# Will this change to a Trainium2 kernel pass its check?

The kernel runs 3 model parts in a row (qwen306, citri, f5) on the 8 cores of one Trainium2 chip. It is written with Tile and Bass and kept as a source tree under src/, which a build step joins into one file. The check builds it, runs it in the instruction-level simulator with the race detector on, and compares the outputs with a reference. The source before the change passes.

## The change

~~~diff
--- a/src/citri/gate.py
+++ b/src/citri/gate.py
@@ -5,11 +5,13 @@
 from src.citri.config import COLS, CT, POSITIONS, WARM
 from src.citri.halo import blank_outside
 ALU, ACT, AX = mybir.AluOpType, mybir.ActivationFunctionType, mybir.AxisListType
-def gate(k, b):
+def gate(k, b, fill):
     nc, q, t, c, ar = k.nc, k.q, k.t, k.consts, k.arena
     n = COLS[b]
     with Section(k, f"citri_gate{b}") as s:
         total = m = s.dve(nc.vector.tensor_reduce(out=t["pool"][:], in_=t["parts"][:].rearrange("p r f -> p f r"), axis=AX.X, op=ALU.add))
+        s.sp.need(m)
+        k.stream.pump(s, fill)
         s.dve.need(m)
         m = s.dve(nc.vector.scalar_tensor_tensor(out=t["pool16"][:], in0=t["pool"][:], scalar=1.0 / POSITIONS, in1=c.span(f"b_down{b}"), op0=ALU.mult, op1=ALU.add))
         half = s.dve(nc.vector.tensor_scalar(out=t["lsh"][:, b, :], in0=c.span(f"ls{b}"), scalar1=0.5, scalar2=None, op0=ALU.mult))
--- a/src/common/arena.py
+++ b/src/common/arena.py
@@ -1,9 +1,9 @@
 from concourse import mybir
 BF16, F32 = mybir.dt.bfloat16, mybir.dt.float32
 P = 128
-RING = 128 * 1024
+RING = 126 * 1024
 KEEP = RING
-WORK = KEEP + 6144
+WORK = KEEP + 8192
 TOTAL = 207 * 1024
 class Arena:
     def __init__(self, nc, stack):
@@ -21,8 +21,8 @@
         t = self.nc.alloc_sbuf_tensor_at(name, list(shape), dtype, offset=self.base + offset)
         self.placed[name] = t
         return t
-    def plan(self, table, prefix):
-        return {n: self.at(f"{prefix}_{n}", shape, dtype, WORK + off) for n, (off, shape, dtype) in table.items()}
+    def plan(self, table, prefix, base=WORK):
+        return {n: self.at(f"{prefix}_{n}", shape, dtype, base + off) for n, (off, shape, dtype) in table.items()}
     def bank(self, i):
         return self.psum[i // 2][:, (i % 2) * 512 : (i % 2 + 1) * 512]
     def bank16(self, i):
--- /dev/null
+++ b/src/common/attend.py
@@ -0,0 +1,77 @@
+from src.common.softmax import RowStats, exp_rows, normalize
+class Attention:
+    def __init__(self, k, s, keys, tensors, stats, scores, collect):
+        self.k, self.s, self.keys = k, s, keys
+        self.prob, self.probT, self.v, self.stat = (tensors[n] for n in ("prob", "probT", "V", "stat"))
+        self.emit, self.collect = scores, collect
+        self.rows = RowStats(self.stat[:, stats:], 2 * len(keys))
+        self.score, self.exp, self.norm, self.turned, self.back, self.mixed, self.out = ({} for _ in range(7))
+        self.last_back = None
+    def p(self, u):
+        return self.prob[:, u // 2 % 2, u % 2, 0 : 128 * self.keys[u // 2]]
+    def scores(self, u):
+        self.s.pe.need(self.exp.get(u - 3))
+        self.score[u] = self.s.pe(self.emit(u, self.k.arena.psum[u % 3]))
+    def softmax(self, u):
+        pair = self.k.arena.psum[u % 3][:, 0 : 128 * self.keys[u // 2]]
+        self.exp[u] = exp_rows(self.k, self.s, self.rows, u, pair, self.p(u), self.score[u], self.turned.get(u // 2 - 2))
+    def turn(self, t, b):
+        s, bank = self.s, self.k.arena.bank16(6)
+        s.pe.need(self.norm[t], self.last_back)
+        for kt in range(b, min(b + 4, self.keys[t])):
+            for h in range(2):
+                at = 256 * (kt - b) + 128 * h
+                m = self.k.nc.tensor.transpose(bank[:, at : at + 128], self.prob[:, t % 2, h, 128 * kt : 128 * kt + 128], self.k.consts.ident[:])
+        self.turned[t] = s.pe(m)
+    def bring(self, t, b):
+        nc, s = self.k.nc, self.s
+        on_dve = b == 0 and t % 2 == 1
+        mover = s.dve if on_dve else s.act
+        mover.need(self.turned[t], self.mixed.get(t - 2))
+        end = min(b + 4, self.keys[t])
+        dst, src = self.probT[:, t % 2, 256 * b : 256 * end], self.k.arena.bank16(6)[:, 0 : 256 * (end - b)]
+        self.last_back = mover(nc.vector.tensor_copy(dst, src) if on_dve else nc.scalar.copy(dst, src))
+        self.back.setdefault(t, []).append(self.last_back)
+    def values(self, t):
+        s, acc = self.s, self.k.arena.bank(7)[:, 0:256]
+        s.pe.need(*self.back[t], self.out.get(t - 1))
+        for kt in range(self.keys[t]):
+            m = self.k.nc.tensor.matmul(acc, self.v[:, kt, :], self.probT[:, t % 2, 256 * kt : 256 * kt + 256], start=kt == 0, stop=kt == self.keys[t] - 1)
+        self.mixed[t] = s.pe(m)
+        s.act.need(self.mixed[t])
+        self.out[t] = self.collect(t, acc)
+    def tail(self, t, step):
+        if step == 0:
+            self.norm[t] = normalize(self.k, self.s, self.rows, 2 * t, [self.p(2 * t), self.p(2 * t + 1)], [self.exp[2 * t], self.exp[2 * t + 1]])
+            self.turn(t, 0)
+        elif step == 1:
+            self.bring(t, 0)
+            if t:
+                self.values(t - 1)
+            if self.keys[t] > 4:
+                self.turn(t, 4)
+        elif self.keys[t] > 4:
+            self.bring(t, 4)
+    def run(self):
+        n = len(self.keys)
+        self.scores(0)
+        for u in range(2 * n):
+            if u + 1 < 2 * n:
+                self.scores(u + 1)
+            self.softmax(u)
+            t = u // 2
+            if u % 2 == 0 and t > 1:
+                self.tail(t - 2, 2)
+            if t:
+                self.tail(t - 1, u % 2)
+        self.tail(n - 2, 2)
+        for step in range(3):
+            self.tail(n - 1, step)
+        self.values(n - 1)
+        ar, last = self.k.arena, n - 1
+        self.s.ends_at(self.turned[last], self.prob, self.k.consts.ident)
+        self.s.ends_at(self.mixed[last], self.probT, self.v)
+        self.s.ends_at(self.norm[last], self.stat)
+        self.s.ends_at(self.exp[2 * n - 1], ar.psum[0], ar.psum[1], ar.psum[2])
+        self.s.ends_at(self.out[last], ar.psum[3])
+
--- a/src/f5/attention.py
+++ b/src/f5/attention.py
@@ -1,6 +1,6 @@
 from concourse import mybir
+from src.common.attend import Attention
 from src.common.order import Section
-from src.common.softmax import RowStats, exp_rows, normalize
 from src.common.warm import warm
 from src.f5.config import KT, QT, SCALE, SHIFT_A, WARM, source
 from src.f5.norm import modulated
@@ -42,7 +42,8 @@
     s.pe.need(biased[2])
     for i in range(QT):
         m = nc.tensor.transpose(ar.bank16(5)[:, 128 * i : 128 * i + 128], f["qb"][:, 2, 128 * i : 128 * i + 128], c.ident[:])
-    s.act.need(s.pe(m))
+    turned = s.pe(m)
+    s.act.need(turned)
     v = s.act(nc.scalar.copy(f["V"][:].rearrange("p i n -> p (i n)"), ar.bank16(5)[:, 0:512]))
     k.stream.free(s, "fqkv", last)
     s.ends_at(last, f["hA"])
@@ -50,44 +51,20 @@
     s.ends_at(out[1], f["t1"], f["t2"], f["turn"], f["cosT"], f["sinT"], f["bk8"], c.cols[2])
     return out[1], v
 def attention(k):
-    nc, f, c, ar = k.nc, k.f, k.consts, k.arena
-    st = RowStats(f["stat"][:], 8)
+    nc, f = k.nc, k.f
     with Section(k, "f5_attention") as s:
-        qk, v = qkv(k, s)
-        read, norm, turned, back, mixed, out = {}, {}, {}, {}, {}, {}
-        for t in range(QT + 2):
-            if t < QT:
-                for h in range(2):
-                    u = 2 * t + h
-                    bank = ar.bank(2 * (t % 2) + h)
-                    s.pe.need(qk, v, read.get(u - 4))
-                    m = s.pe(nc.tensor.matmul(bank, f["qkT"][64 * h : 64 * h + 64, 0, 128 * t : 128 * t + 128], f["qkT"][64 * h : 64 * h + 64, 1, :], start=True, stop=True))
-                    read[u] = exp_rows(k, s, st, u, bank, f["prob"][:, t % 2, h, :], m, turned.get(t - 2))
-            if 1 <= t <= QT:
-                i = t - 1
-                bank = ar.bank16(4 + i % 2)
-                norm[i] = normalize(k, s, st, 2 * i, [f["prob"][:, i % 2, h, :] for h in range(2)], [read[2 * i], read[2 * i + 1]])
-                s.pe.need(norm[i], back.get(i - 2))
-                for kt in range(QT):
-                    for h in range(2):
-                        m = nc.tensor.transpose(bank[:, 256 * kt + 128 * h : 256 * kt + 128 * h + 128], f["prob"][:, i % 2, h, 128 * kt : 128 * kt + 128], c.ident[:])
-                turned[i] = s.pe(m)
-                s.dve.need(turned[i], mixed.get(i - 2))
-                back[i] = s.dve(nc.vector.tensor_copy(f["probT"][:, i % 2, :], bank))
-            if t >= 2:
-                i = t - 2
-                acc = ar.bank(6 + i % 2)[:, 0:256]
-                s.pe.need(back[i], out.get(i - 2))
-                for kt in range(QT):
-                    m = nc.tensor.matmul(acc, f["V"][:, kt, :], f["probT"][:, i % 2, 256 * kt : 256 * kt + 256], start=kt == 0, stop=kt == QT - 1)
-                mixed[i] = s.pe(m)
-                s.act.need(mixed[i])
-                for h in range(2):
-                    dst = f["mS"][64 * h : 64 * h + 64, 2 * i : 2 * i + 2, :].rearrange("p s t -> p (s t)")
-                    out[i] = s.act(nc.scalar.copy(dst, acc[64 * h : 64 * h + 64, 128 * h : 128 * h + 128]))
-        s.ends_at(turned[3], f["prob"], f["qkT"], c.ident)
-        s.ends_at(mixed[3], f["probT"], f["V"], ar.psum[2])
-        s.ends_at(norm[3], f["stat"])
-        s.ends_at(out[3], f["mS"], ar.psum[3])
-        s.ends_at(read[7], ar.psum[0], ar.psum[1])
+        ready = qkv(k, s)
+        def scores(u, pair):
+            i, h = u // 2, 64 * (u % 2)
+            s.pe.need(*ready)
+            return nc.tensor.matmul(pair[:, 0:512], f["qkT"][h : h + 64, 0, 128 * i : 128 * i + 128], f["qkT"][h : h + 64, 1, :], start=True, stop=True)
+        def collect(t, acc):
+            for h in (0, 64):
+                dst = f["mS"][h : h + 64, 2 * t : 2 * t + 2, :].rearrange("p s t -> p (s t)")
+                m = s.act(nc.scalar.copy(dst, acc[h : h + 64, 2 * h : 2 * h + 128]))
+            return m
+        a = Attention(k, s, [QT] * QT, f, 0, scores, collect)
+        a.run()
+        s.ends_at(a.score[7], f["qkT"])
+        s.ends_at(a.out[3], f["mS"])
 
--- a/src/f5/plan.py
+++ b/src/f5/plan.py
@@ -1,11 +1,13 @@
 from src.common.arena import BF16, F32, P
+KEPT = {
+    "turn": (5504, [P, P], BF16),
+    "cosT": (6144, [P, 512], BF16),
+    "sinT": (7168, [P, 512], BF16),
+}
 TABLE = {
     "cnat": (74240, [P, 2, 4, 32], BF16),
-    "c32": (54272, [32, 2, 512], BF16),
-    "cosT": (56320, [P, 512], BF16),
-    "sinT": (57344, [P, 512], BF16),
-    "turn": (58368, [P, P], BF16),
-    "spread": (58624, [32, P], BF16),
+    "c32": (66048, [32, 2, 512], BF16),
+    "spread": (68096, [32, P], BF16),
     "th": (58880, [P, 8], F32),
     "sc16": (58912, [P, 8], BF16),
     "modS": (58944, [P, 6], F32),
--- a/src/f5/setup.py
+++ b/src/f5/setup.py
@@ -38,7 +38,6 @@
 def own_part(k):
     nc, f, c, ar = k.nc, k.f, k.consts, k.arena
     with Section(k, "f5_setup") as s:
-        tables(k, s)
         cond = c.span("f5_cond")
         m = s.act(nc.scalar.activation(f["th"][:], cond, ACT.Tanh, scale=0.5))
         s.dve.need(m)
--- a/src/qwen306/attention.py
+++ b/src/qwen306/attention.py
@@ -1,6 +1,6 @@
+from src.common.attend import Attention
 from src.common.order import Section
-from src.common.softmax import RowStats, exp_rows, normalize
-from src.qwen306.config import A_TILES, B_TILES, TILES
+from src.qwen306.config import A_TILES, B_TILES
 ORDER = [*A_TILES, *B_TILES]
 def place_of(q, i):
     if i in A_TILES:
@@ -8,85 +8,21 @@
         return q["mixS"][:, 0, j : j + 2, :, :], 2
     j = 16 * B_TILES.index(i)
     return q["mixS"][:, 1, :, :, j : j + 16], 8
-class Attention:
-    def __init__(self, k, s):
-        self.k, self.s, self.rows = k, s, RowStats(k.q["stat"][:, 64:112], 16)
-        self.score, self.exp, self.norm, self.turned, self.back, self.mixed, self.out = ({} for _ in range(7))
-        self.last_back = None
-    def scores(self, u):
-        nc, q, c, s = self.k.nc, self.k.q, self.k.consts, self.s
-        i, h, pair = ORDER[u // 2], u % 2, self.k.arena.psum[u % 3]
-        n = 128 * (i + 1)
-        s.pe.need(self.exp.get(u - 3))
-        for c0 in range(0, n, 512):
-            c1 = min(c0 + 512, n)
-            nc.tensor.matmul(pair[:, c0:c1], q["qkT"][:, h, 128 * i : 128 * i + 128], q["qkT"][:, 2, c0:c1], start=True, stop=c1 < n)
-        self.score[u] = s.pe(nc.tensor.matmul(pair[:, n - 128 : n], c.ident[:], c.mask[:], start=False, stop=True))
-    def softmax(self, u):
-        n = 128 * (ORDER[u // 2] + 1)
-        p = self.k.q["prob"][:, u // 2 % 2, u % 2, 0:n]
-        self.exp[u] = exp_rows(self.k, self.s, self.rows, u, self.k.arena.psum[u % 3][:, 0:n], p, self.score[u], self.turned.get(u // 2 - 2))
-    def turn(self, t, b):
-        q, s, bank = self.k.q, self.s, self.k.arena.bank16(6)
-        s.pe.need(self.norm[t], self.last_back)
-        for kt in range(b, min(b + 4, ORDER[t] + 1)):
-            for h in range(2):
-                m = self.k.nc.tensor.transpose(bank[:, 256 * (kt - b) + 128 * h : 256 * (kt - b) + 128 * h + 128], q["prob"][:, t % 2, h, 128 * kt : 128 * kt + 128], self.k.consts.ident[:])
-        self.turned[t] = s.pe(m)
-    def bring(self, t, b):
-        nc, q, s = self.k.nc, self.k.q, self.s
-        on_dve = b == 0 and t % 2 == 1
-        mover = s.dve if on_dve else s.act
-        mover.need(self.turned[t], self.mixed.get(t - 2))
-        end = min(b + 4, ORDER[t] + 1)
-        dst, src = q["probT"][:, t % 2, 256 * b : 256 * end], self.k.arena.bank16(6)[:, 0 : 256 * (end - b)]
-        self.last_back = mover(nc.vector.tensor_copy(dst, src) if on_dve else nc.scalar.copy(dst, src))
-        self.back.setdefault(t, []).append(self.last_back)
-    def values(self, t):
-        k, nc, q, s = self.k, self.k.nc, self.k.q, self.s
-        i, acc = ORDER[t], k.arena.bank(7)[:, 0:256]
-        s.pe.need(*self.back[t], self.out.get(t - 1))
-        for kt in range(i + 1):
-            m = nc.tensor.matmul(acc, q["V"][:, kt, :], q["probT"][:, t % 2, 256 * kt : 256 * kt + 256], start=kt == 0, stop=kt == i)
-        self.mixed[t] = s.pe(m)
-        s.act.need(self.mixed[t])
-        dst, ns = place_of(q, i)
-        self.out[t] = s.act(nc.scalar.copy(dst, acc.rearrange("p (h s t) -> p s h t", h=2, s=ns)))
-    def tail(self, t, step):
-        n = ORDER[t] + 1
-        if step == 0:
-            p = [self.k.q["prob"][:, t % 2, h, 0 : 128 * n] for h in range(2)]
-            self.norm[t] = normalize(self.k, self.s, self.rows, 2 * t, p, [self.exp[2 * t], self.exp[2 * t + 1]])
-            self.turn(t, 0)
-        elif step == 1:
-            self.bring(t, 0)
-            if t:
-                self.values(t - 1)
-            if n > 4:
-                self.turn(t, 4)
-        elif n > 4:
-            self.bring(t, 4)
 def attention(k):
-    q, c, ar = k.q, k.consts, k.arena
+    nc, q, c = k.nc, k.q, k.consts
     with Section(k, "qwen_attention") as s:
-        a = Attention(k, s)
-        a.scores(0)
-        for u in range(2 * TILES):
-            if u + 1 < 2 * TILES:
-                a.scores(u + 1)
-            a.softmax(u)
-            t = u // 2
-            if u % 2 == 0 and t > 1:
-                a.tail(t - 2, 2)
-            if t:
-                a.tail(t - 1, u % 2)
-        a.tail(TILES - 2, 2)
-        for step in range(3):
-            a.tail(TILES - 1, step)
-        a.values(TILES - 1)
-        s.ends_at(a.turned[7], q["prob"], q["qkT"], c.ident, c.mask)
-        s.ends_at(a.mixed[7], q["probT"], q["V"])
-        s.ends_at(a.norm[7], q["stat"])
-        s.ends_at(a.exp[15], ar.psum[0], ar.psum[1], ar.psum[2])
-        s.ends_at(a.out[7], q["mixS"], ar.psum[3])
+        def scores(u, pair):
+            i, h = ORDER[u // 2], u % 2
+            n = 128 * (i + 1)
+            for c0 in range(0, n, 512):
+                c1 = min(c0 + 512, n)
+                nc.tensor.matmul(pair[:, c0:c1], q["qkT"][:, h, 128 * i : 128 * i + 128], q["qkT"][:, 2, c0:c1], start=True, stop=c1 < n)
+            return nc.tensor.matmul(pair[:, n - 128 : n], c.ident[:], c.mask[:], start=False, stop=True)
+        def collect(t, acc):
+            dst, ns = place_of(q, ORDER[t])
+            return s.act(nc.scalar.copy(dst, acc.rearrange("p (h s t) -> p s h t", h=2, s=ns)))
+        a = Attention(k, s, [i + 1 for i in ORDER], q, 64, scores, collect)
+        a.run()
+        s.ends_at(a.score[15], q["qkT"], c.mask)
+        s.ends_at(a.out[7], q["mixS"])
 
--- a/src/qwen306/start.py
+++ b/src/qwen306/start.py
@@ -1,6 +1,6 @@
 from concourse import mybir
 from src.common.order import Section
-from src.f5.setup import load as f5_load
+from src.f5.setup import load as f5_load, tables as f5_tables
 ALU = mybir.AluOpType
 def start(k):
     nc, ins, q, c = k.nc, k.ins, k.q, k.consts
@@ -36,6 +36,7 @@
     with Section(k, "turn_vectors") as s:
         for page in (1, 2):
             k.consts.turn_rows(s, page, 5 + page - 1, ())
+        f5_tables(k, s)
 def vectors(k):
     ins, c = k.ins, k.consts
     with Section(k, "vectors") as s:
--- a/src/schedule.py
+++ b/src/schedule.py
@@ -2,6 +2,7 @@
 from src.citri import halo
 from src.citri import plan as cplan
 from src.citri.mix import mix
+from src.common.arena import KEEP
 from src.common.exchange import exchange
 from src.f5 import attention as f5_attention
 from src.f5 import mlp as f5_mlp
@@ -14,7 +15,7 @@
 from src.qwen306.qkv import qkv
 from src.qwen306.start import start, turn_vectors, vectors
 def plans(k):
-    k.q, k.t, k.f = k.arena.plan(qplan.TABLE, "q"), k.arena.plan(cplan.TABLE, "c"), k.arena.plan(fplan.TABLE, "f")
+    k.q, k.t, k.f = k.arena.plan(qplan.TABLE, "q"), k.arena.plan(cplan.TABLE, "c"), k.arena.plan(fplan.TABLE, "f") | k.arena.plan(fplan.KEPT, "f", KEEP)
     for loads in (qplan.loads, cplan.loads, fplan.loads):
         k.stream.plan(loads(k.ins))
 def run(k):
@@ -44,14 +45,12 @@
         halo.gather(k, x)
 def citri(k):
     mix(k, 0, "fup0")
+    modulation(k)
+    citri_gate.gate(k, 0, "fdown0")
     qmlp.collect(k)
-    citri_gate.gate(k, 0)
-    k.stream.fill("fdown0")
-    mix(k, 1, "fdown1")
-    modulation(k)
+    mix(k, 1, None)
+    citri_gate.gate(k, 1, "fdown3")
     qmlp.store(k)
-    citri_gate.gate(k, 1)
-    k.stream.fill("fdown3")
 def f5(k):
     f = k.f
     with exchange(k, f["hA"][:]) as x:
~~~

## Review

The diff moves turn, cosT and sinT of f5 into a KEPT table based at KEEP, and moves c32 and spread to offsets 66048 and 68096 of WORK. This look reads src/f5/plan.py: which tiles of the f5 table lie at those offsets, and what are the sizes of the rest?

~~~text
$ cat -n src/f5/plan.py | sed -n '1,60p'
1	from src.common.arena import BF16, F32, P
2	TABLE = {
3	    "cnat": (74240, [P, 2, 4, 32], BF16),
4	    "c32": (54272, [32, 2, 512], BF16),
5	    "cosT": (56320, [P, 512], BF16),
6	    "sinT": (57344, [P, 512], BF16),
7	    "turn": (58368, [P, P], BF16),
8	    "spread": (58624, [32, P], BF16),
9	    "th": (58880, [P, 8], F32),
10	    "sc16": (58912, [P, 8], BF16),
11	    "modS": (58944, [P, 6], F32),
12	    "mod": (58976, [P, 48], F32),
13	    "mod1": (59168, [P, 16], F32),
14	    "mb": (59232, [P, 16], F32),
15	    "bk8": (59296, [P, 1], F32),
16	    "rs": (59328, [P, 1], F32),
17	    "xb": (0, [P, 8, 64], F32),
18	    "cen": (2048, [P, 8, 64], F32),
19	    "nrm": (4096, [P, 8, 64], F32),
20	    "sq": (6144, [P, 8, 64], BF16),
21	    "hS": (7168, [P, 8, 64], BF16),
22	    "hA": (8192, [P, 8, 8, 64], BF16),
23	    "qb": (16384, [P, 3, 512], BF16),
24	    "t1": (59392, [P, 2, 512], BF16),
25	    "t2": (61440, [P, 2, 512], BF16),
26	    "qkT": (63488, [P, 2, 512], BF16),
27	    "V": (65536, [P, 4, 128], BF16),
28	    "diag": (66560, [P, 64], F32),
29	    "dg": (70912, [P, 64], F32),
30	    "prob": (40960, [P, 2, 2, 512], BF16),
31	    "probT": (45056, [P, 2, 1024], BF16),
32	    "stat": (49152, [P, 32], F32),
33	    "mS": (49280, [P, 8, 64], BF16),
34	    "mA": (50304, [P, 8, 64], BF16),
35	    "x2": (51328, [P, 8, 64], F32),
36	    "h2": (66816, [P, 8, 64], BF16),
37	    "hid": (67840, [P, 16, 64], BF16),
38	    "y2T": (69888, [P, 8, 64], BF16),
39	    "y2n": (19456, [64, 1024], BF16),
40	    "y2all": (24416, [64, 8, 1024], BF16),
41	}
42	def loads(ins):
43	    def cut(k, a=0, b=None):
44	        return lambda t: t[:].rearrange("p (k n) -> p k n", k=k)[:, :, a:b]
45	    def rows(w):
46	        return w.rearrange("(k p) n -> p k n", p=P)
47	    out = [(f"fmod{j}", 3072, [(cut(8), rows(ins["f5_w_mod"][:, 384 * j : 384 * (j + 1)]))]) for j in range(2)]
48	    out.append(("fqkv", 3072, [(cut(8, 128 * j, 128 * (j + 1)), rows(ins[f"f5_w_{n}"])) for j, n in enumerate("qkv")]))
49	    out += [(f"fwo{j}", 4096, [(cut(4), rows(ins["f5_w_o"][512 * j : 512 * (j + 1), :]))]) for j in range(2)]
50	    out += [(f"fup{j}", 4096, [(cut(8), rows(ins["f5_w_up"][:, 512 * j : 512 * (j + 1)]))]) for j in range(4)]
51	    out += [(f"fdown{j}", 4096, [(cut(4), rows(ins["f5_w_down"][512 * j : 512 * (j + 1), :]))]) for j in range(4)]
52	    return out
~~~

The plan shows c32 at its new offset spanning 66048 to 68096 and overlapping V, diag, h2 and hid of f5, and KEPT leaving bytes 0 to 5504 of KEEP to others. This look, from the arena hunk of the diff, asks: who places tensors at KEEP or reads RING, and who calls the f5 tables and c32, cosT, sinT, turn and spread?

~~~text
$ grep -rnE 'KEEP|RING|\bkeep\b|tables\(|"c32"|"cosT"|"sinT"|"turn"|"spread"|"cnat"|f5_load|\.plan\(' src
src/schedule.py:17:    k.q, k.t, k.f = k.arena.plan(qplan.TABLE, "q"), k.arena.plan(cplan.TABLE, "c"), k.arena.plan(fplan.TABLE, "f")
src/schedule.py:19:        k.stream.plan(loads(k.ins))
src/qwen306/start.py:3:from src.f5.setup import load as f5_load
src/qwen306/start.py:45:        f5_load(k, s)
src/qwen306/mlp.py:72:            def keep(b, mark):
src/qwen306/mlp.py:75:            last = down(k, s, q["hidP"], prod, 2, keep)
src/qwen306/qkv.py:16:def tables(k, s):
src/qwen306/qkv.py:72:                tab = tables(k, s)
src/common/arena.py:4:RING = 128 * 1024
src/common/arena.py:5:KEEP = RING
src/common/arena.py:6:WORK = KEEP + 6144
src/common/arena.py:14:        self.warm = self.at("warm", [P, 512], BF16, KEEP + 4480)
src/common/stream.py:1:from src.common.arena import BF16, P, RING
src/common/stream.py:16:            if self.head + 2 * cols > RING:
src/common/consts.py:2:from src.common.arena import BF16, F32, KEEP, P
src/common/consts.py:8:        self.ident = at("ident", [P, P], BF16, KEEP)
src/common/consts.py:9:        self.ones = at("ones", [P, P], BF16, KEEP + 256)
src/common/consts.py:10:        self.mask = at("mask", [P, P], BF16, KEEP + 512)
src/common/consts.py:11:        self.rows = [at(f"rows{i}", [P, P], BF16, KEEP + 768 + 256 * i) for i in range(3)]
src/common/consts.py:12:        self.cols = [at(f"cols{i}", [P, P], F32, KEEP + 1536 + 512 * i) for i in range(3)]
src/common/consts.py:13:        self.eps6 = at("eps6", [P, 1], F32, KEEP + 3072)
src/common/consts.py:14:        self.minus_half = at("minus_half", [P, 1], F32, KEEP + 3104)
src/common/consts.py:15:        self.ident32 = at("ident32", [P, P], F32, KEEP + 3200)
src/common/consts.py:16:        self.ones32 = at("ones32", [P, P], F32, KEEP + 3712)
src/common/consts.py:17:        self.cols16 = at("cols16", [P, P], BF16, KEEP + 4224)
src/f5/setup.py:8:        m = s.dma(k.loads[14], k.f["cnat"][:, j], k.ins[n].rearrange("(i p) f -> p i f", p=128))
src/f5/setup.py:9:    s.ends_at(m, k.f["cnat"])
src/f5/setup.py:10:def tables(k, s):
src/f5/setup.py:12:    a = s.pool(nc.gpsimd.memset(f["turn"][:], 0.0))
src/f5/setup.py:13:    b = s.pool(nc.gpsimd.memset(f["spread"][:], 0.0))
src/f5/setup.py:16:        half = f["turn"][:].rearrange("p (i e) -> p i e", e=2)[:, :, odd]
src/f5/setup.py:18:    wide = f["spread"][:].rearrange("p (h i e) -> p h i e", h=2, e=2)
src/f5/setup.py:22:            m = nc.tensor.transpose(ar.bank16(7)[0:32, 512 * j + 128 * i : 512 * j + 128 * i + 128], f["cnat"][:, j, i, :], c.ident[:])
src/f5/setup.py:24:    m = s.dve(nc.vector.tensor_copy(f["c32"][:].rearrange("p j n -> p (j n)"), ar.bank16(7)[0:32, :]))
src/f5/setup.py:26:    for j, n in enumerate(("cosT", "sinT")):
src/f5/setup.py:27:        m = s.pe(nc.tensor.matmul(ar.bank(7), f["spread"][:], f["c32"][:, j, :], start=True, stop=True))
src/f5/setup.py:31:    s.ends_at(turn, f["turn"])
src/f5/setup.py:32:    s.ends_at(m, f["spread"], f["cnat"], f["c32"], f["cosT"], f["sinT"], ar.psum[3], c.ident)
src/f5/setup.py:41:        tables(k, s)
src/f5/plan.py:3:    "cnat": (74240, [P, 2, 4, 32], BF16),
(49 lines in all)
~~~

The listing, cut short at its limit, places consts at KEEP up to cols16 at 4224, and warm (1024 bytes) from 4480 to 5504, where turn now starts; stream.py line 16 reads RING. This look asks: how do fill, pump and free count, which semaphores order ring reuse, and what does the smaller RING alter?

~~~text
$ cat -n src/common/stream.py | sed -n '1,75p'
1	from src.common.arena import BF16, P, RING
2	from src.common.order import Section
3	SEMS = 24
4	class Item:
5	    def __init__(self, name, cols, parts):
6	        self.name, self.cols, self.parts = name, cols, parts
7	        self.at = self.t = self.sem = self.mark = self.section = self.freed = None
8	class Stream:
9	    def __init__(self, kit):
10	        self.kit = kit
11	        self.sems = [kit.tc.alloc_semaphore(f"ring{i}") for i in range(SEMS)]
12	        self.items, self.order, self.issued, self.head = {}, [], 0, 0
13	    def plan(self, loads):
14	        for name, cols, parts in loads:
15	            self.items[name] = item = Item(name, cols, parts)
16	            if self.head + 2 * cols > RING:
17	                self.head = 0
18	            item.at, item.sem = self.head, self.sems[len(self.order) % SEMS]
19	            item.t = self.kit.arena.at(f"w_{name}", [P, cols], BF16, item.at)
20	            self.head += (2 * cols + 31) // 32 * 32
21	            self.order.append(item)
22	    def overwritten(self, item):
23	        end = item.at + 2 * item.cols
24	        return [o for o in self.order[: self.order.index(item)] if o.at < end and item.at < o.at + 2 * o.cols]
25	    def fill(self, last, *after):
26	        with Section(self.kit, f"stream_{last}") as s:
27	            self.pump(s, last)
28	    def pump(self, s, last, engines=()):
29	        while self.issued < len(self.order):
30	            item = self.order[self.issued]
31	            self.issued += 1
32	            for before in self.overwritten(item):
33	                assert before.freed, f"{item.name} would overwrite {before.name}, still in use"
34	                if before.freed[0] is s:
35	                    s.sp.need(before.freed[1])
36	            for j, (view, src) in enumerate(item.parts):
37	                item.mark = s.dma(item.sem, view(item.t), src, engines[j] if engines else None)
38	            item.section = s
39	            s.ends_at(item.mark, item.t)
40	            if item.name == last:
41	                return item
42	    def use(self, s, name):
43	        item = self.items[name]
44	        assert item.section is not None, f"{name} is not loaded yet"
45	        return item, (item.mark if item.section is s else None)
46	    def free(self, s, name, mark):
47	        self.items[name].freed = (s, mark)
48	        s.ends_at(mark, self.items[name].t)
~~~

Stream.plan gives items fixed places in the ring; Stream.pump issues their loads in that order, asserts that overwritten items were freed, and adds a wait itself only for a free in the same section; with last set to None it would issue the rest of the order. The diff calls mix(k, 1, None). This look asks: does mix pass its third argument to pump or fill?

~~~text
$ cat -n src/citri/mix.py | sed -n '1,70p'
1	from concourse import mybir
2	from src.common.exchange import exchange
3	from src.common.norm import spread_rstd
4	from src.common.order import Section
5	from src.common.warm import warm
6	from src.citri.config import A_AT, B_AT, C, COLS, CT, EPS, HT, TAPS, WARM
7	from src.citri.halo import own_columns
8	ALU, ACT, AX = mybir.AluOpType, mybir.ActivationFunctionType, mybir.AxisListType
9	BACK = 1024.0 / C
10	def diagonals(k, s, b, part):
11	    for i in range(10 * part, 10 * part + 10):
12	        m = s.dve(k.nc.vector.tensor_scalar(out=k.t[f"dg{b}"][:, i, :], in0=k.consts.ident[:], scalar1=k.consts.col(f"taps{b}", i), scalar2=None, op0=ALU.mult))
13	    s.ends_at(m, k.t[f"dg{b}"], k.consts.cols[1], k.consts.ident)
14	def mix(k, b, fill):
15	    t = k.t
16	    with exchange(k, t["parts"][:]) as x:
17	        block(k, b, fill)
18	        x.all_gather(t["parts"][:], t["part"][:], "R p f -> S p R f")
19	def block(k, b, fill):
20	    nc, t, c, ar = k.nc, k.t, k.consts, k.arena
21	    n, xc, dg = COLS[b], k.t[f"xc{b}"], k.t[f"dg{b}"]
22	    cols = lambda name: t[name][:, :, 0:n]
23	    part3 = lambda bank: bank[:, 0 : 3 * n].rearrange("p (k n) -> p k n", k=3)
24	    tap = c.where[f"taps{b}"][1]
25	    with Section(k, f"citri_mix{b}") as s:
26	        if b == 0:
27	            own = own_columns(k, s)
28	            warm(k, s, WARM["halo"], 4)
29	            s.pe.need(own)
30	            s.sp.need(own)
31	            k.stream.pump(s, fill)
32	        u = []
33	        for i in range(CT):
34	            acc = part3(ar.bank(i // 3))[:, i % 3, :]
35	            for j in range(TAPS):
36	                m = nc.tensor.matmul(acc, dg[:, j * CT + i, :], xc[:, i, j : j + n], start=j == 0, stop=j == TAPS - 1)
37	            if i % 3 == 2:
38	                s.act.need(s.pe(m))
39	                u.append(s.act(nc.scalar.copy(cols("uf")[:, i - 2 : i + 1, :], part3(ar.bank(i // 3)))))
40	        mean = ar.bank(2)[:, 0:n]
41	        for i in range(CT):
42	            for j in range(TAPS):
43	                col = c.cols16[:, tap + j * CT + i : tap + j * CT + i + 1].to_broadcast([128, 128])
44	                m = nc.tensor.matmul(mean, col, xc[:, i, j : j + n], start=i + j == 0, stop=i == CT - 1 and j == TAPS - 1)
45	        conv = s.pe(m)
46	        warm(k, s, WARM["square"], 4)
47	        s.dve.need(conv, *u)
48	        m = s.dve(nc.vector.tensor_scalar(out=t["nrm"][:, 0, 0:n], in0=mean, scalar1=1.0 / C, scalar2=None, op0=ALU.mult))
49	        s.dve.need(m)
50	        cen, sq = [], []
51	        for g in range(2):
52	            x = cols("uf")[:, 3 * g : 3 * g + 3, :]
53	            cen.append(s.dve(nc.vector.tensor_tensor(out=cols("cen")[:, 3 * g : 3 * g + 3, :], in0=x, in1=t["nrm"][:, 0:1, 0:n].to_broadcast([128, 3, n]), op=ALU.subtract)))
54	            s.act.need(cen[g])
55	            sq.append(s.act(nc.scalar.activation(cols("sq")[:, 3 * g : 3 * g + 3, :], cols("cen")[:, 3 * g : 3 * g + 3, :], ACT.Square)))
56	        wide, spread = spread_rstd(k, s, [t["sq"][:, i, 0:n] for i in range(CT)], [sq[i // 3] for i in range(CT)], n, BACK, EPS, 3, t["rs"], t["diag"], WARM["power"], 4)
57	        warm(k, s, WARM["norm"], 4)
58	        s.dve.need(spread, cen[1])
59	        m = s.dve(nc.vector.tensor_tensor(out=cols("nrm"), in0=cols("cen"), in1=wide.unsqueeze(1).to_broadcast([128, CT, n]), op=ALU.mult))
60	        s.ends_at(m, ar.psum[1])
61	        s.dve.need(m)
62	        s.act.need(m)
63	        h = []
64	        for i in range(CT):
65	            x, out, gain, bias = t["nrm"][:, i, 0:n], t["h"][:, i, 0:n], c.col(f"g_a{b}", i), c.col(f"b_a{b}", i)
66	            if i % 2:
67	                h.append(s.act(nc.scalar.activation(out, x, ACT.Identity, bias=bias, scale=gain)))
68	            else:
69	                h.append(s.dve(nc.vector.tensor_scalar(out=out, in0=x, scalar1=gain, scalar2=bias, op0=ALU.mult, op1=ALU.add)))
70	        gelu, sums = [], []
~~~

The same open point stands beside it: a pump inside a section leans on Section for frees made in other sections. This look, from the import of Section in stream.py, asks: how do need, dma and ends_at order one section after another, and how are semaphores counted?

~~~text
$ cat -n src/common/order.py | sed -n '1,80p'
1	from typing import NamedTuple
2	class Mark(NamedTuple):
3	    lane: object
4	    n: int
5	class Lane:
6	    def __init__(self, engine, sem):
7	        self.engine, self.sem, self.n, self.seen = engine, sem, 0, {}
8	    def __call__(self, inst):
9	        inst.then_inc(self.sem, 1)
10	        self.n += 1
11	        return Mark(self, self.n)
12	    def need(self, *marks):
13	        for m in marks:
14	            if m is not None and self.seen.get(m.lane, 0) < m.n:
15	                self.engine.wait_ge(m.lane.sem, m.n)
16	                self.seen[m.lane] = m.n
17	class Section:
18	    def __init__(self, kit, name):
19	        self.kit, self.name, nc = kit, name, kit.nc
20	        self.pe = Lane(nc.tensor, kit.sems["pe"])
21	        self.act = Lane(nc.scalar, kit.sems["act"])
22	        self.dve = Lane(nc.vector, kit.sems["dve"])
23	        self.pool = Lane(nc.gpsimd, kit.sems["pool"])
24	        self.sp = Lane(nc.sync, kit.sems["sp"])
25	        self.dmas, self.ends, self.done = {}, {}, {}
26	    def __enter__(self):
27	        self.guard = self.kit.tc.tile_critical(name=self.name, done=self.done)
28	        self.guard.__enter__()
29	        return self
30	    def dma(self, sem, out, in_, engine=None):
31	        lane = self.dmas.setdefault(id(sem), Lane(None, sem))
32	        (engine or self.kit.nc.sync).dma_start(out=out, in_=in_).then_inc(sem, 16)
33	        lane.n += 16
34	        return Mark(lane, lane.n)
35	    def ends_at(self, mark, *tensors):
36	        for t in tensors:
37	            self.ends[id(t)] = (t, mark)
38	    def __exit__(self, *exc):
39	        if exc[0] is None:
40	            for t, mark in self.ends.values():
41	                self.done.setdefault((mark.lane.sem, mark.n), []).append(t[:])
42	            for lane in (self.pe, self.act, self.dve, self.pool, self.sp, *self.dmas.values()):
43	                if lane.n:
44	                    self.done.setdefault((lane.sem, lane.n), [])
45	        return self.guard.__exit__(*exc)
~~~

Mix pumps on line 31 within the branch for b equal to 0, and lines after 70 were not shown; order.py closes a section through tile_critical and its done map, with lane counts from zero in every section. Hazards named: ring overwrite before a free, KEEP overlap, c32 bytes, bank 7, gate pump. Where are the fills, pumps, uses and frees?

~~~text
$ grep -rnE 'stream\.(pump|fill|free|use|plan)|\bfill\b|out\.append\(\(|out \+= |out = \[' src
src/citri/mix.py:14:def mix(k, b, fill):
src/citri/mix.py:17:        block(k, b, fill)
src/citri/mix.py:19:def block(k, b, fill):
src/citri/mix.py:31:            k.stream.pump(s, fill)
src/citri/mix.py:72:            item, loaded = k.stream.use(s, f"cup{b}{g}")
src/citri/mix.py:93:        downs = [k.stream.use(s, f"cdown{b}{j}") for j in range(3)]
src/citri/mix.py:111:            k.stream.free(s, f"cup{b}{j}", gelu[j])
src/citri/mix.py:112:            k.stream.free(s, f"cdown{b}{j}", last)
src/citri/gate.py:16:        w, _ = k.stream.use(s, f"cse{b}")
src/citri/gate.py:43:        k.stream.free(s, f"cse{b}", last)
src/citri/plan.py:38:    out = []
src/citri/plan.py:41:            out.append((f"cup{b}{j}", 3072, [(cut(6), rows(ins[f"citri_w_up{b}"][:, 512 * j : 512 * (j + 1)]))]))
src/citri/plan.py:43:            out.append((f"cdown{b}{j}", 3072, [(cut(4), rows(ins[f"citri_w_down{b}"][512 * j : 512 * (j + 1), :]))]))
src/citri/plan.py:44:        out.append((f"cse{b}", 1344, [
src/schedule.py:19:        k.stream.plan(loads(k.ins))
src/schedule.py:30:    k.stream.fill("cup02")
src/schedule.py:38:    k.stream.fill("cse0")
src/schedule.py:40:    k.stream.fill("fmod0")
src/schedule.py:49:    k.stream.fill("fdown0")
src/schedule.py:54:    k.stream.fill("fdown3")
src/qwen306/start.py:14:        k.stream.pump(s, "wqkv", (nc.sync, nc.scalar, nc.scalar))
src/qwen306/start.py:34:    k.stream.fill("wo3")
src/qwen306/mlp.py:17:            item, loaded = k.stream.use(s, f"{w}{j}")
src/qwen306/mlp.py:27:                k.stream.free(s, f"{w}{j}", done[-1])
src/qwen306/mlp.py:39:    item = [k.stream.use(s, f"down{j}") for j in range(GROUPS)]
src/qwen306/mlp.py:71:            out = []
src/qwen306/mlp.py:89:            k.stream.free(s, f"down{j}", last)
src/qwen306/plan.py:50:    out = [("wqkv", 4096, [(block(at, n), ins[f"qwen306_w_{w}"].rearrange("(p k) n -> p k n", k=8)) for w, at, n in QKV])]
src/qwen306/plan.py:52:        out.append((f"wo{j}", 4096, [(cut(4), rows(ins["qwen306_w_o"][512 * j : 512 * (j + 1), :]))]))
src/qwen306/plan.py:55:            out.append((f"{w}{j}", 4096, [(cut(8), rows(ins[f"qwen306_w_{w}"][:, 512 * j : 512 * (j + 1)]))]))
src/qwen306/plan.py:57:        out.append((f"down{j}", 4096, [(cut(4), rows(ins["qwen306_w_down"][512 * j : 512 * (j + 1), :]))]))
src/qwen306/qkv.py:50:        item, loaded = k.stream.use(s, "wqkv")
src/qwen306/qkv.py:106:        k.stream.free(s, "wqkv", pe_q[7])
src/qwen306/oproj.py:22:    need = [k.stream.use(s, f"wo{j}") for j in range(4)]
src/qwen306/oproj.py:48:        k.stream.free(s, f"wo{j}", heads)
src/common/stream.py:25:    def fill(self, last, *after):
src/common/consts.py:30:        ident = s.pool(nc.gpsimd.affine_select(out=self.ident[:], in_=self.ident[:], pattern=[[-1, P]], compare_op=ALU.not_equal, fill=1.0, base=0, channel_multiplier=1))
src/common/consts.py:32:        mask = s.pool(nc.gpsimd.affine_select(out=self.mask[:], in_=self.mask[:], pattern=[[-1, P]], compare_op=ALU.is_ge, fill=FAR, base=0, channel_multiplier=1))
src/build.py:196:        out += LOADED[name].joined()
src/f5/mlp.py:12:        wo = [k.stream.use(s, f"fwo{j}") for j in range(2)]
(58 lines in all)
~~~

Mix shows one pump, on line 31 under b equal to 0, so None on block 1 pumps nothing; the listing stopped before the f5 frees. This look, from qplan in the schedule hunk, reads src/qwen306/plan.py: which qwen tiles cover 66048 to 68352 or 74240 on, and which items fill the ring ahead of citri?

~~~text
$ cat -n src/qwen306/plan.py | sed -n '1,60p'
1	from src.common.arena import BF16, F32, P
2	from src.qwen306.config import GROUPS
3	QKV = (("q", 0, 256), ("k", 256, 128), ("v", 384, 128))
4	TABLE = {
5	    **{f"xin{i}": (2048 * i, [P, 1024], BF16) for i in range(8)},
6	    "xT": (66048, [P, 4, 8, 128], BF16),
7	    "ropeA": (20480, [P, 8, 2, 128], BF16),
8	    "ropeB": (24576, [P, 8, 2, 128], BF16),
9	    "cos": (32768, [P, 8, 64], BF16),
10	    "sin": (33792, [P, 8, 64], BF16),
11	    "gain": (35840, [P, 256], BF16),
12	    "ga16": (36352, [P, 8], BF16),
13	    "ga": (36384, [P, 8], F32),
14	    "qk": (36864, [P, 2, 384], BF16),
15	    "t1": (38400, [P, 2, 384], BF16),
16	    "t2": (39936, [P, 2, 384], BF16),
17	    "rop": (41472, [P, 2, 384], BF16),
18	    "junkx": (43008, [P, 1024], BF16),
19	    "junk": (28672, [P, 2, 384], BF16),
20	    "stat": (45056, [P, 128], F32),
21	    "qkT": (45568, [P, 3, 1024], BF16),
22	    "V": (51712, [P, 8, 128], BF16),
23	    "prob": (0, [P, 2, 2, 1024], BF16),
24	    "probT": (8192, [P, 2, 2048], BF16),
25	    "mixS": (53760, [P, 2, 8, 2, 64], BF16),
26	    "mixA": (57856, [P, 2, 8, 2, 64], BF16),
27	    "xo": (61952, [P, 1024], BF16),
28	    "xoT": (64000, [P, 8, 128], BF16),
29	    "x2T": (0, [P, 8, 128], F32),
30	    "sqT": (16384, [P, 8, 128], BF16),
31	    "h2T": (18432, [P, 8, 128], BF16),
32	    "hidO": (20480, [P, 12, 128], BF16),
33	    "hidP": (23552, [P, 12, 128], BF16),
34	    "h2P": (8576, [P, 8, 128], BF16),
35	    "h2S": (14720, [P, 8, 128], BF16),
36	    "partS": (10624, [P, 8, 128], F32),
37	    "partR": (70144, [P, 8, 128], F32),
38	    "sil": (26624, [P, 2, 512], F32),
39	    "rb": (30720, [P, 128], F32),
40	    "y0T": (31232, [P, 8, 128], BF16),
41	    "y0n": (33280, [P, 1024], BF16),
42	    "y0all": (36864, [P, 8, 1024], BF16),
43	}
44	def loads(ins):
45	    def cut(k):
46	        return lambda t: t[:].rearrange("p (k n) -> p k n", k=k)
47	    def rows(w):
48	        return w.rearrange("(k p) n -> p k n", p=P)
49	    block = lambda at, n: lambda t: t[:, 8 * at : 8 * (at + n)].rearrange("p (k n) -> p k n", k=8)
50	    out = [("wqkv", 4096, [(block(at, n), ins[f"qwen306_w_{w}"].rearrange("(p k) n -> p k n", k=8)) for w, at, n in QKV])]
51	    for j in range(4):
52	        out.append((f"wo{j}", 4096, [(cut(4), rows(ins["qwen306_w_o"][512 * j : 512 * (j + 1), :]))]))
53	    for j in range(GROUPS):
54	        for w in ("gate", "up"):
55	            out.append((f"{w}{j}", 4096, [(cut(8), rows(ins[f"qwen306_w_{w}"][:, 512 * j : 512 * (j + 1)]))]))
56	    for j in range(GROUPS):
57	        out.append((f"down{j}", 4096, [(cut(4), rows(ins["qwen306_w_down"][512 * j : 512 * (j + 1), :]))]))
58	    return out
~~~

The qwen table puts xT at 66048 to 74240, over the new c32 and spread, while no qwen tile reaches 74240; xoT stops at 66048. Hazards now: xT against c32, and the f5 modulation tiles against citri tiles. This look, from the diff's schedule hunk, asks: when do turn_vectors, qkv, modulation and the exchanges run?

~~~text
$ cat -n src/schedule.py | sed -n '1,80p'
1	from src.citri import gate as citri_gate
2	from src.citri import halo
3	from src.citri import plan as cplan
4	from src.citri.mix import mix
5	from src.common.exchange import exchange
6	from src.f5 import attention as f5_attention
7	from src.f5 import mlp as f5_mlp
8	from src.f5 import plan as fplan
9	from src.f5.setup import modulation
10	from src.qwen306 import mlp as qmlp
11	from src.qwen306 import plan as qplan
12	from src.qwen306.attention import attention
13	from src.qwen306.oproj import own_x
14	from src.qwen306.qkv import qkv
15	from src.qwen306.start import start, turn_vectors, vectors
16	def plans(k):
17	    k.q, k.t, k.f = k.arena.plan(qplan.TABLE, "q"), k.arena.plan(cplan.TABLE, "c"), k.arena.plan(fplan.TABLE, "f")
18	    for loads in (qplan.loads, cplan.loads, fplan.loads):
19	        k.stream.plan(loads(k.ins))
20	def run(k):
21	    plans(k)
22	    qwen(k)
23	    citri(k)
24	    f5(k)
25	def qwen(k):
26	    q = k.q
27	    start(k)
28	    qkv(k)
29	    own_x(k)
30	    k.stream.fill("cup02")
31	    vectors(k)
32	    halves = [tuple(q[n][:, h].rearrange("p r h t -> p r (h t)") for n in ("mixA", "mixS")) for h in range(2)]
33	    with exchange(k, q["mixA"][:]) as x:
34	        attention(k)
35	        x.all_to_all(halves, "R p S f -> S p R f")
36	    turn_vectors(k)
37	    qmlp.own_pass(k)
38	    k.stream.fill("cse0")
39	    qmlp.partner_pass(k)
40	    k.stream.fill("fmod0")
41	    with exchange(k, k.t["eA"][:]) as x:
42	        qmlp.finish(k)
43	        halo.edges(k)
44	        halo.gather(k, x)
45	def citri(k):
46	    mix(k, 0, "fup0")
47	    qmlp.collect(k)
48	    citri_gate.gate(k, 0)
49	    k.stream.fill("fdown0")
50	    mix(k, 1, "fdown1")
51	    modulation(k)
52	    qmlp.store(k)
53	    citri_gate.gate(k, 1)
54	    k.stream.fill("fdown3")
55	def f5(k):
56	    f = k.f
57	    with exchange(k, f["hA"][:]) as x:
58	        f5_attention.enter(k)
59	        x.all_gather(f["hA"][:].rearrange("p r k t -> p r (k t)"), f["hS"][:].rearrange("p k t -> p (k t)"), "R p f -> S p R f")
60	    citri_gate.turn_out(k)
61	    with exchange(k, f["mA"][:]) as x:
62	        f5_attention.attention(k)
63	        x.all_to_all([(f["mA"][:], f["mS"][:])], "R p S t -> S p R t")
64	    citri_gate.store(k)
65	    with exchange(k, f["y2all"][:], stream="out") as x:
66	        f5_mlp.mlp(k)
67	        x.to_zero(f["y2all"][:], f["y2n"][:])
68	    f5_mlp.store(k)
~~~

The schedule runs turn_vectors after attention and its all_to_all, and before own_pass; the diff puts modulation ahead of gate 0 and mix 1, and qmlp.store behind gate 1. This look, from cplan in the schedule hunk, asks: which citri tiles overlap 58880 to 59332, the range 66048 on, or y0all at 36864 to 53248?

~~~text
$ cat -n src/citri/plan.py | sed -n '1,52p'
1	from src.citri.config import EDGE
2	from src.common.arena import BF16, F32, P
3	TABLE = {
4	    "dg0": (53760, [P, 30, 128], BF16),
5	    "dg1": (61440, [P, 30, 128], BF16),
6	    "xc0": (4096, [P, 6, 96], BF16),
7	    "xc1": (5248, [P, 6, 96], BF16),
8	    "eS": (6400, [P, 2, EDGE], BF16),
9	    "eA": (6624, [P, 18, EDGE], BF16),
10	    "uf": (8576, [P, 6, 92], F32),
11	    "cen": (10784, [P, 6, 92], F32),
12	    "sq": (12992, [P, 6, 92], BF16),
13	    "nrm": (14112, [P, 6, 92], F32),
14	    "h": (70144, [P, 6, 92], BF16),
15	    "hid": (71264, [P, 12, 92], BF16),
16	    "yb": (16384, [P, 6, 92], F32),
17	    "x1": (18592, [P, 6, 92], F32),
18	    "sums": (20800, [P, 3, 12], F32),
19	    "sums16": (20960, [P, 12], BF16),
20	    "part": (20992, [P, 6], F32),
21	    "parts": (21024, [P, 8, 6], F32),
22	    "pool": (21216, [P, 6], F32),
23	    "pool16": (21248, [P, 6], BF16),
24	    "z16": (21280, [P, 1], BF16),
25	    "gate": (21312, [P, 6], F32),
26	    "lsh": (21344, [P, 2, 6], F32),
27	    "rs": (21408, [P, 1], F32),
28	    "diag": (21440, [P, 92], F32),
29	    "y1T": (21824, [P, 6, 88], BF16),
30	    "y1n": (22880, [P, 768], BF16),
31	    "y1all": (24416, [P, 8, 768], BF16),
32	}
33	def loads(ins):
34	    def cut(k):
35	        return lambda t: t[:, 0:3072].rearrange("p (k n) -> p k n", k=k)
36	    def rows(w):
37	        return w.rearrange("(k p) n -> p k n", p=P)
38	    out = []
39	    for b in (0, 1):
40	        for j in range(3):
41	            out.append((f"cup{b}{j}", 3072, [(cut(6), rows(ins[f"citri_w_up{b}"][:, 512 * j : 512 * (j + 1)]))]))
42	        for j in range(3):
43	            out.append((f"cdown{b}{j}", 3072, [(cut(4), rows(ins[f"citri_w_down{b}"][512 * j : 512 * (j + 1), :]))]))
44	        out.append((f"cse{b}", 1344, [
45	            (lambda t: t[:, 0:576].rearrange("p (k n) -> p k n", k=6), rows(ins[f"citri_w_sq{b}"])),
46	            (lambda t: t[0:96, 576:1344], ins[f"citri_w_ex{b}"][:, :]),
47	        ]))
48	    return out
~~~

Still open beside it is what tables and own_part hold, since the diff calls tables from turn_vectors. This look, from the src/f5/setup.py hunk, asks: which banks and tiles do tables, own_part and modulation read, write and end, and in what engine order?

~~~text
$ cat -n src/f5/setup.py | sed -n '1,75p'
1	from concourse import mybir
2	from src.common.exchange import exchange
3	from src.common.order import Section
4	from src.f5.config import GATE_A, GATE_M, KT, SCALE, SCALE_A, SCALE_M
5	ALU, ACT = mybir.AluOpType, mybir.ActivationFunctionType
6	def load(k, s):
7	    for j, n in enumerate(("f5_cos", "f5_sin")):
8	        m = s.dma(k.loads[14], k.f["cnat"][:, j], k.ins[n].rearrange("(i p) f -> p i f", p=128))
9	    s.ends_at(m, k.f["cnat"])
10	def tables(k, s):
11	    nc, f, c, ar = k.nc, k.f, k.consts, k.arena
12	    a = s.pool(nc.gpsimd.memset(f["turn"][:], 0.0))
13	    b = s.pool(nc.gpsimd.memset(f["spread"][:], 0.0))
14	    s.pool.need(a, b)
15	    for odd, fill in ((1, 1.0), (0, -1.0)):
16	        half = f["turn"][:].rearrange("p (i e) -> p i e", e=2)[:, :, odd]
17	        turn = s.pool(nc.gpsimd.affine_select(out=half, in_=half, pattern=[[-2, 64]], compare_op=ALU.not_equal, fill=fill, base=odd - 1, channel_multiplier=1))
18	    wide = f["spread"][:].rearrange("p (h i e) -> p h i e", h=2, e=2)
19	    spread = s.pool(nc.gpsimd.affine_select(out=wide, in_=wide, pattern=[[0, 2], [-1, 32], [0, 2]], compare_op=ALU.not_equal, fill=1.0, base=0, channel_multiplier=1))
20	    for j in range(2):
21	        for i in range(4):
22	            m = nc.tensor.transpose(ar.bank16(7)[0:32, 512 * j + 128 * i : 512 * j + 128 * i + 128], f["cnat"][:, j, i, :], c.ident[:])
23	    s.dve.need(s.pe(m))
24	    m = s.dve(nc.vector.tensor_copy(f["c32"][:].rearrange("p j n -> p (j n)"), ar.bank16(7)[0:32, :]))
25	    s.pe.need(m, spread)
26	    for j, n in enumerate(("cosT", "sinT")):
27	        m = s.pe(nc.tensor.matmul(ar.bank(7), f["spread"][:], f["c32"][:, j, :], start=True, stop=True))
28	        s.dve.need(m)
29	        m = s.dve(nc.vector.tensor_copy(f[n][:], ar.bank(7)))
30	        s.pe.need(m)
31	    s.ends_at(turn, f["turn"])
32	    s.ends_at(m, f["spread"], f["cnat"], f["c32"], f["cosT"], f["sinT"], ar.psum[3], c.ident)
33	def modulation(k):
34	    f = k.f
35	    with exchange(k, f["mod"][:], stream="mod") as x:
36	        own_part(k)
37	        x.all_gather(f["mod"][:].rearrange("p (r f) -> p r f", r=8), f["modS"][:], "R p f -> S p R f")
38	def own_part(k):
39	    nc, f, c, ar = k.nc, k.f, k.consts, k.arena
40	    with Section(k, "f5_setup") as s:
41	        tables(k, s)
42	        cond = c.span("f5_cond")
43	        m = s.act(nc.scalar.activation(f["th"][:], cond, ACT.Tanh, scale=0.5))
44	        s.dve.need(m)
45	        m = s.dve(nc.vector.scalar_tensor_tensor(out=f["th"][:], in0=f["th"][:], scalar=1.0, in1=cond, op0=ALU.add, op1=ALU.mult))
46	        s.dve.need(m)
47	        m = s.dve(nc.vector.tensor_scalar(out=f["sc16"][:], in0=f["th"][:], scalar1=0.5, scalar2=None, op0=ALU.mult))
48	        bk = s.dve(nc.vector.tensor_scalar(out=f["bk8"][:], in0=c.span("f5_b_k"), scalar1=SCALE, scalar2=None, op0=ALU.mult))
49	        s.pe.need(m)
50	        for i in range(6):
51	            item, loaded = k.stream.use(s, f"fmod{i // 3}")
52	            s.pe.need(loaded)
53	            w = item.t[:].rearrange("p (k n) -> p k n", k=KT)
54	            for kk in range(KT):
55	                m = nc.tensor.matmul(ar.bank(7)[:, i : i + 1], w[:, kk, 128 * (i % 3) : 128 * (i % 3) + 128], f["sc16"][:, kk : kk + 1], start=kk == 0, stop=kk == KT - 1)
56	        last = s.pe(m)
57	        s.dve.need(last)
58	        m = s.dve(nc.vector.tensor_tensor(out=f["modS"][:], in0=ar.bank(7)[:, 0:6], in1=c.span("f5_b_mod"), op=ALU.add))
59	        for j in range(2):
60	            k.stream.free(s, f"fmod{j}", last)
61	        s.ends_at(m, f["modS"], f["th"], f["sc16"], f["bk8"], c.cols[2], ar.psum[3])
62	def derived(k, s):
63	    nc, f, c = k.nc, k.f, k.consts
64	    for j, (scale, gate, bias) in enumerate(((SCALE_A, GATE_A, "f5_b_o"), (SCALE_M, GATE_M, "f5_b_down"))):
65	        nc.vector.tensor_scalar(out=f["mod1"][:, 8 * j : 8 * j + 8], in0=f["mod"][:, 8 * scale : 8 * scale + 8], scalar1=1.0, scalar2=None, op0=ALU.add)
66	        m = s.dve(nc.vector.tensor_tensor(out=f["mb"][:, 8 * j : 8 * j + 8], in0=f["mod"][:, 8 * gate : 8 * gate + 8], in1=c.span(bias), op=ALU.mult))
67	    s.ends_at(m, f["mod"], f["mod1"], f["mb"], c.cols[2])
68	    return m
~~~

Citri's dg0 covers the modulation tiles at 58880 to 59332 and dg1 (61440 to 69120) covers c32 and spread, so order decides; tables uses bank 7 and ends psum 3 on DVE. This look, from the exchange calls in schedule.py, asks: which semaphores and queues do the parts, mod and other exchanges share, and what claims a buffer?

~~~text
$ cat -n src/common/exchange.py | sed -n '1,80p'
1	from contextlib import contextmanager
2	from concourse import mybir
3	from concourse.replica_groups import CoreAddress, get_dma_mask_from_physical, logical_to_physical_core_id
4	ALL = [list(range(8))]
5	@contextmanager
6	def exchange(k, *outs, stream=None):
7	    with k.tc.collective(replica_groups=ALL, shared_outs=list(outs), sems=1, stream=stream, alternate_barrier_sems=True) as cc:
8	        yield Group(k, cc)
9	class Group:
10	    def __init__(self, k, cc):
11	        self.k, self.cc, self.sem = k, cc, cc.sems[0]
12	    def all_to_all(self, pairs, pattern):
13	        inc = sum(self.cc.remote_dma_broadcast_einops(out, src, remote_sem=self.sem, rearrange=pattern) for out, src in pairs)
14	        self.cc.wait_inc(self.sem, inc, acquire=[out for out, _ in pairs])
15	    def all_gather(self, out, src, pattern):
16	        inc = self.cc.remote_dma_broadcast_einops(out, src, remote_sem=self.sem, repeat=pattern)
17	        self.cc.wait_inc(self.sem, inc, acquire=[out])
18	    def arms(self):
19	        for arm in self.k.tc.SwitchCoreId([mybir.EngineType.Pool]):
20	            rank, me = arm.logical % 8, arm.pa.phys
21	            def route(to, frm=me, arm=arm, rank=rank):
22	                phys = logical_to_physical_core_id(arm.logical - rank + to, arm.node_id_4)
23	                at = CoreAddress.from_physical(phys)
24	                return dict(pid=at.pnc, routing_id=at.rid, dma_engine_mask=get_dma_mask_from_physical(frm, phys))
25	            yield arm, rank, route
26	    def to_partner(self, out, src):
27	        for _, rank, route in self.arms():
28	            way = route(rank ^ 1)
29	            self.cc.remote_dma(out, src, remote_sem=self.sem, **way)
30	            got = way["dma_engine_mask"].bit_count()
31	        self.cc.wait_inc(self.sem, got, acquire=[out])
32	    def to_zero(self, out, src):
33	        for arm, rank, route in self.arms():
34	            if rank:
35	                self.cc.remote_dma(out[:, rank], src, remote_sem=self.sem, **route(0))
36	            else:
37	                peers = [logical_to_physical_core_id(arm.logical + r, arm.node_id_4) for r in range(1, 8)]
38	                self.cc.wait_entry_barrier(synchronizes=[out])
39	                self.cc.wait_inc(self.sem, sum(route(0, frm=p)["dma_engine_mask"].bit_count() for p in peers), acquire=[out])
~~~

Tables joins turn_rows in one section, and both may end psum 3 and c.ident under one key of the ends map. This look, from the turn_rows call in the start.py hunk, asks: which banks does turn_rows write for page 2, which engine reads them last, and which tile does page 1 fill?

~~~text
$ cat -n src/common/consts.py | sed -n '18,80p'
18	        self.where, self.used = {}, [0, 0, 0]
19	    def build(self, s):
20	        nc = self.kit.nc
21	        m0 = s.dve(nc.vector.memset(self.ident[:], 0.0))
22	        m1 = s.dve(nc.vector.memset(self.mask[:], 0.0))
23	        one = s.dve(nc.vector.memset(self.ones[:], 2.0**-10))
24	        eps = s.dve(nc.vector.memset(self.eps6[:], 1e-6))
25	        half = s.dve(nc.vector.memset(self.minus_half[:], -0.5))
26	        full = s.dve(nc.vector.memset(self.ones32[:], 1.0))
27	        s.ends_at(s.dve(nc.vector.memset(self.kit.arena.warm[:], 0.0)), self.kit.arena.warm)
28	        s.ends_at(s.dve(nc.vector.memset(self.rows[2][:], 0.0)), self.rows[2])
29	        s.pool.need(m0)
30	        ident = s.pool(nc.gpsimd.affine_select(out=self.ident[:], in_=self.ident[:], pattern=[[-1, P]], compare_op=ALU.not_equal, fill=1.0, base=0, channel_multiplier=1))
31	        s.pool.need(m1)
32	        mask = s.pool(nc.gpsimd.affine_select(out=self.mask[:], in_=self.mask[:], pattern=[[-1, P]], compare_op=ALU.is_ge, fill=FAR, base=0, channel_multiplier=1))
33	        s.dve.need(ident)
34	        wide = s.dve(nc.vector.tensor_copy(self.ident32[:], self.ident[:]))
35	        s.ends_at(wide, self.ident, self.ident32, self.ones, self.ones32, self.eps6, self.minus_half)
36	        s.ends_at(mask, self.mask)
37	        return ident
38	    def place(self, name, page, n):
39	        self.where[name] = (page, self.used[page], n)
40	        self.used[page] += n
41	        assert self.used[page] <= P, name
42	        return self.where[name]
43	    def load_rows(self, s, sem, vectors, page, engine=None):
44	        mark = None
45	        for name, v in vectors.items():
46	            flat = v[:] if len(v.shape) == 1 else v[:, :].flatten()
47	            width = min(P, flat.shape[0])
48	            _, r, n = self.place(name, page, flat.shape[0] // width)
49	            mark = s.dma(sem, self.rows[page][r : r + n, 0:width], flat.rearrange("(r f) -> r f", f=width), engine)
50	        s.ends_at(mark, self.rows[page])
51	        return mark
52	    def turn_rows(self, s, page, bank, ready):
53	        nc, n = self.kit.nc, self.used[page]
54	        s.pe.need(*ready)
55	        t = self.kit.arena.bank16(bank)[:, 0:n]
56	        done = s.pe(nc.tensor.transpose(t, self.rows[page][0:n, :], self.ident[0:n, 0:n]))
57	        s.dve.need(done)
58	        mark = s.dve(nc.vector.tensor_copy(self.cols[page][:, 0:n], t))
59	        if page == 1:
60	            s.dve.need(mark)
61	            mark = s.dve(nc.vector.tensor_copy(self.cols16[:, 0:n], self.cols[1][:, 0:n]))
62	            s.ends_at(mark, self.cols16)
63	        s.ends_at(mark, self.cols[page], self.rows[page], self.ident, self.kit.arena.psum[bank // 2])
64	        return mark
65	    def col(self, name, i=0):
66	        page, r, n = self.where[name]
67	        return self.cols[page][:, r + i : r + i + 1]
68	    def span(self, name):
69	        page, r, n = self.where[name]
70	        return self.cols[page][:, r : r + n]
71	    def bias_row(self, name, i, n):
72	        page, r, _ = self.where[name]
73	        rows = self.used[page]
74	        return self.rows[page][0:rows, :], self.ident[0:rows, r + i : r + i + 1].to_broadcast([rows, n])
~~~

Consts lines 52 to 64 showed turn_rows copying banks 5 and 6 on DVE and page 1 filling cols[1]; exchange lines 7 to 17 showed a collective with one semaphore, an optional stream and a wait that acquires the buffer. The f5 attention lines were not shown, so the bank question there stays open. Does the changed kernel pass?

## Verdict

1. The change moves tables into turn_vectors, fills into gate, modulation ahead of gate 0, and shares one Attention class.
2. KEEP: consts and warm end at 4480 + 1024 = 5504, where turn starts; cosT and sinT end at 8192. WORK stays 134 KiB.
3. c32 formerly met dg0 and mixS, and spread met dg0 and mixA; now they lie at 66048 to 68352, under xT and dg1. The schedule calls qkv before turn_vectors. diagonals reads cols[1], which turn_rows page 1 fills, so dg1 likely comes later. setup.py line 32 ends c32 and spread.
4. turn_rows reads bank 6 on DVE; tables ends psum 3 on a later DVE mark, so replacing the end loses nothing.
5. Modulation tiles (58880 to 59332) lie in dg0, used by mix 0, which precedes modulation; Tile likely orders the release.
6. mix pumps only when b is 0, so None issues nothing. Every overwritten item must be freed at build. The gate pumps follow mix's frees (mix.py 111-112), and SP waits on the DVE mark. fdown3 ends far below cse1, likely (GROUPS taken as 3).
7. Open: f5 qkv's bank readers, softmax.py, and collective internals for stream mod. The new scores wait on out[1] and v; later banks follow norm and back marks.
8. The heaviest risk is the reuse of c32 and spread bytes; program order and ends_at cover it, so the kernel likely passes.

Forecast: passes.

## The check

~~~text
tile_stack_qwen306_citri_f5.py: 30 modules, 1491 lines
Relative error of output 0 in the simulator: 2.984e-03
Relative error of output 1 in the simulator: 3.466e-03
Relative error of output 2 in the simulator: 4.298e-03
1 passed
~~~

## What the pass rests on

The run passed with relative errors of at most 4.298e-03 on the three outputs, which leaves the f5 bank question undecided by any line. The tables call now stands between the all_to_all into mixA and the oproj code that grep pointed to. This look asks: which lines of src/qwen306/oproj.py read mixA, on which engine, and what marks end it?

~~~text
$ cat -n src/qwen306/oproj.py | sed -n '1,60p'
1	from concourse import bass, mybir
2	from src.common.norm import mean_over_width
3	from src.qwen306.config import KT, OT
4	ALU, ACT = mybir.AluOpType, mybir.ActivationFunctionType
5	def own_x(k):
6	    nc, x, xo = k.nc, k.ins["qwen306_x"], k.q["xo"]
7	    pid = nc.sync.partition_id()
8	    nc.sync.dma_start(out=xo[0:64, :], in_=x[bass.ds(pid * 64 + 384, 64), :])
9	    for j, tile in enumerate((7, 0, 1, 2)):
10	        nc.sync.dma_start(out=xo[64 + 16 * j : 80 + 16 * j, :], in_=x[bass.ds(pid * 16 + 128 * tile, 16), :])
11	def turn_own_x(k, s):
12	    nc, q, ar = k.nc, k.q, k.arena
13	    for kk in range(KT):
14	        m = nc.tensor.transpose(ar.bank16(4)[:, 128 * kk : 128 * kk + 128], q["xo"][:, 128 * kk : 128 * kk + 128], k.consts.ident[:])
15	    turned = s.pe(m)
16	    s.act.need(turned)
17	    s.ends_at(turned, q["xo"], k.consts.ident)
18	    return s.act(nc.scalar.copy(q["xoT"][:].rearrange("p k n -> p (k n)"), ar.bank16(4)))
19	def oproj(k, s):
20	    nc, q, c, ar = k.nc, k.q, k.consts, k.arena
21	    xo = turn_own_x(k, s)
22	    need = [k.stream.use(s, f"wo{j}") for j in range(4)]
23	    x2, sq = [], []
24	    for m8 in range(KT):
25	        acc = ar.bank(m8 // 4)[:, 128 * (m8 % 4) : 128 * (m8 % 4) + 128]
26	        for kk in range(OT):
27	            w = need[kk // 4][0].t[:].rearrange("p (k n) -> p k n", k=4)[:, kk % 4, 128 * m8 : 128 * m8 + 128]
28	            s.pe.need(need[kk // 4][1])
29	            m = nc.tensor.matmul(acc.rearrange("p (h n) -> p h n", h=2), w, q["mixA"][:, :, kk // 2, kk % 2, :], start=kk == 0, stop=kk == OT - 1)
30	        if m8 in (3, 5, 7):
31	            heads, lo = s.pe(m), (0, 4, 6)[len(x2)]
32	            s.dve.need(heads, xo)
33	            part = lambda name: q[name][:, lo : m8 + 1, :].rearrange("p k n -> p (k n)")
34	            x2.append(s.dve(nc.vector.tensor_tensor(out=part("x2T"), in0=ar.bank(m8 // 4)[:, 128 * (lo % 4) : 128 * (m8 % 4) + 128], in1=part("xoT"), op=ALU.add)))
35	            s.act.need(x2[-1])
36	            sq.append(s.act(nc.scalar.activation(part("sqT"), part("x2T"), ACT.Square)))
37	            s.pe.need(x2[-1])
38	    acc = ar.bank(4)[:, 0:128]
39	    s.pe.need(xo)
40	    mean = mean_over_width(k, s, acc, [q["sqT"][:, i, :] for i in range(KT)], sq)
41	    s.act.need(mean)
42	    r = s.act(nc.scalar.activation(q["rb"][:], acc, ACT.Ln, bias=c.eps6[:]))
43	    s.act.need(r)
44	    r = s.act(nc.scalar.activation(q["rb"][:], q["rb"][:], ACT.Exp, scale=-0.5))
45	    s.dve.need(r, x2[-1])
46	    h = [s.dve(nc.vector.scalar_tensor_tensor(out=q["h2T"][:, i, :], in0=q["x2T"][:, i, :], scalar=c.col("g_m", i), in1=q["rb"][:], op0=ALU.mult, op1=ALU.mult)) for i in range(KT)]
47	    for j in range(4):
48	        k.stream.free(s, f"wo{j}", heads)
49	    s.ends_at(heads, q["mixA"])
50	    s.ends_at(x2[-1], q["xoT"])
51	    s.ends_at(mean, q["sqT"], c.ones)
52	    s.ends_at(r, c.eps6)
53	    s.ends_at(h[-1], q["x2T"], q["h2T"], q["rb"], c.cols[0])
54	    return h
~~~

The order that decides a placement test is how Tile treats a write to bytes of a tensor that an exchange has filled and nobody has read. This look, from that question, asks: which library lines raise the conflict or the uninitialized message, and which describe acquire?

~~~text
$ grep -rnE 'potentially conflicting|uninitialized|acquire=' lib/concourse
(library or docs, not printed)
~~~

Oproj line 29 multiplies with mixA on PE and line 49 ends it at heads, and the schedule runs this after turn_vectors; the library listing pointed to lib/concourse/tile.py without settling the wait for arrivals. Placing cosT at the start of mixA tests the KEPT choice. Does the check then find a read of overwritten bytes?

The KEPT base holds cosT outside WORK, so that tables, now run in turn_vectors, writes it while mixA (57856 to 61952 of WORK) still waits to be read by oproj.py line 29. An offset of 66048 from KEEP is 8192 + 57856, the first bytes of mixA. DVE then writes cosT at setup.py line 29 after mixA is filled and before PE reads it. Without the KEPT placement the projection should read table bytes as attention output, and dg0 (53760 to 61440) should later overwrite cosT as well.

~~~diff
--- a/src/f5/plan.py
+++ b/src/f5/plan.py
@@ -1,7 +1,7 @@
 from src.common.arena import BF16, F32, P
 KEPT = {
     "turn": (5504, [P, P], BF16),
-    "cosT": (6144, [P, 512], BF16),
+    "cosT": (66048, [P, 512], BF16),
     "sinT": (7168, [P, 512], BF16),
 }
 TABLE = {
~~~

A bad read, no deadlock: the build likely succeeds and the simulator stops at src/qwen306/oproj.py line 29, where the matmul reads mixA and finds bytes last written through cosT, with the potentially conflicting message.

~~~text
tile_stack_qwen306_citri_f5.py: 30 modules, 1491 lines
E   concourse.bass_interp.WorkerFailure: Worker process crashed during simulation: 1 (exit code 1), 2 (exit code 1), 3 (exit code 1), 4 (exit code 1), 5 (exit code 1), 6 (exit code 1), 7 (exit code 1), 8 (exit code 1)
E   Worker 1 raised RuntimeError: Attempt to read data for sbuf tensor timed_kernel/q_mixA_139 (id: 50) accessed memory that's potentially conflicting with
E     - timed_kernel/f_cosT_220 (debug: Some(OpDebugInfo(OpDebugInfoData { op_name: None, tensorizer_id: None, filename: Some("tile_stack_qwen306_citri_f5.py"), lineno: Some(24), bass_funcname: Some("common_arena__Arena.at"), kernel_name: Some("test_tile_stack_qwen306_citri_f5:timed_kernel"), 
E    [len(self.mem_ids) = 173]
E   caused by RuntimeError: in instruction I-1446: OpDebugInfo(OpDebugInfoData { op_name: None, tensorizer_id: None, filename: Some("tile_stack_qwen306_citri_f5.py"), lineno: Some(706), bass_funcname: Some("qwen306_oproj__oproj"), kernel_name: Some("test_tile_stack_qwen306_citri_f5:timed_kernel"), 
E   (The other workers' errors are in this exception's `raised`, and on stderr.)
1 failed
~~~

## Why

Tables now runs in turn_vectors, after the all_to_all into mixA and before PE reads mixA at src/qwen306/oproj.py line 29. The changed src/f5/plan.py puts turn, cosT and sinT within 5504 to 8192 of KEEP, and c32 and spread at 66048 to 68352 of WORK, so tables writes none of mixA's bytes (57856 to 61952 of WORK); the check passed. With cosT alone moved to mixA's first bytes, oproj's read of q_mixA failed as potentially conflicting with f_cosT. The runs do not isolate the other table tiles, the gate pumps, the moved modulation or the shared Attention class.

In these runs the check failed with a table tile on mixA's bytes written between the all_to_all and oproj's read, and passed with such tiles written after that read, as before the change, or placed elsewhere.

Read before the verdict: src/f5/plan.py:1-60, src/common/stream.py:1-75, src/citri/mix.py:1-70, src/common/order.py:1-80, src/qwen306/plan.py:1-60, src/schedule.py:1-80, src/citri/plan.py:1-52, src/f5/setup.py:1-75, src/common/exchange.py:1-80, src/common/consts.py:18-80.
